# Will this change to a Trainium2 kernel pass its check?

The kernel runs 3 model parts in a row (bitnet, griffin, tinyllama) on the 8 cores of one Trainium2 chip. It is written with Tile and Bass and kept as a source tree under src/, which a build step joins into one file. The check builds it, runs it in the instruction-level simulator with the race detector on, and compares the outputs with a reference. The source before the change passes.

## The change

~~~diff
--- a/src/common/exchange.py
+++ b/src/common/exchange.py
@@ -28,6 +28,14 @@
         return sent
     def gather(self, every, mine, after=None):
         return self.send(every, mine, "R p f -> S p R f", after)
+    def scatter(self, every, mine, after=None):
+        sem = self.free.pop(0)
+        inc = self.cc.remote_dma_broadcast_einops(every, mine, remote_sem=sem, rearrange="R p S f -> S p R f")
+        if after is not None:
+            wait_for(self.tc, self.cc.last_trigger, after, "the landing bytes are free")
+        sent = self.cc.last_trigger
+        self.cc.wait_inc(sem, inc, acquire=[every])
+        return sent
     def stack(self, every, mine, after=None):
         return self.send(every, mine, "R p f -> S (R p) f", after)
 
--- a/src/griffin/down.py
+++ b/src/griffin/down.py
@@ -1,22 +1,29 @@
 from src.common.dims import ALU, CORES, P
 from src.common.matmul import Sum, Turns
-from src.griffin.config import FF_BLOCKS, T, TH, slot, tokens
-from src.griffin.up import hidden, landing
-def run(k, h, ready):
+from src.griffin.config import FF_BLOCKS, OWN_H, T, TH, slot, tokens
+from src.griffin.up import hidden
+def landing(k, h):
+    return k.ex.view("ex_a", OWN_H, h * CORES * OWN_H)
+def project(k, h):
     nc, ar = k.nc, k.ar
-    hid = landing(k, h)
-    ps = [ar.bank(f"g_down{h}", j, (P, TH), k.f32) for j in range(2)]
-    sums = [Sum(nc, p[:], CORES * FF_BLOCKS) for p in ps]
-    def part(i, j):
-        return [(ar.sb("g_wd")[:, FF_BLOCKS * r + i, j * P : j * P + P], hid[:, r, hidden(i)]) for r in range(CORES)]
-    for blocks in ((0, 1), (2, 3)):
-        for j in range(2):
-            for i in blocks:
-                sums[j].add(part(i, j))
-            if 3 in blocks:
-                y, x2 = ar.sb("g_y")[:, j * T : j * T + T][:, tokens(h)], ar.sb("g_x2")[:, slot(h)][:, j * TH : (j + 1) * TH]
-                nc.vector.tensor_tensor(y, ps[j][:], x2, ALU.add)
-                ready(k, j)
+    hid, mine = ar.sb(f"g_hid{h}"), ar.sb(f"g_part{h}")
+    for n in range(4):
+        ps = ar.bank(f"g_down{h}", n, (P, 4, TH), k.f32)
+        for i in range(4):
+            at = (4 * n + i) * P
+            Sum(nc, ps[:, i, :], FF_BLOCKS).add([(ar.sb("g_wd")[:, c, at : at + P], hid[:, hidden(c)]) for c in range(FF_BLOCKS)])
+        (nc.scalar.copy if n % 2 else nc.vector.tensor_copy)(mine[:, 2 * n : 2 * n + 2, :], ps[:].rearrange("p (s j) t -> p s (j t)", j=2))
+    k.marks[f"y1_{h}"] = k.ex.scatter(landing(k, h), mine[:])
+def collect(k, h, ready):
+    nc, ar = k.nc, k.ar
+    got = landing(k, h)
+    for j in range(2):
+        at = slice(j * TH, (j + 1) * TH)
+        ps = ar.bank("g_sum", 2 * h + j, (P, TH), k.f32)
+        Sum(nc, ps[:], CORES).add([(ar.sb("ident")[:], got[:, r, at]) for r in range(CORES)])
+        y = ar.sb("g_y")[:, j * T : j * T + T][:, tokens(h)]
+        nc.vector.tensor_tensor(y, ps[:], ar.sb("g_x2")[:, slot(h)][:, at], ALU.add)
+        ready(k, j)
 def rows(k, h):
     ar = k.ar
     ps = Turns(k.nc, ar, "g_rows").bank((P, 2 * P))
--- a/src/griffin/plan.py
+++ b/src/griffin/plan.py
@@ -1,7 +1,7 @@
 from src.common.arena import Item
 from src.common.dims import BF, CORES, F32, P
 from src.common.stages import B_DOWN, B_UP, G_DOWN, G_GATE, G_OUT, G_PROJ, G_UP, T_OUT
-from src.griffin.config import CHUNKS, FF_BLOCKS, FF_OWN, OWN, T, TAPS, TH
+from src.griffin.config import CHUNKS, D, FF_BLOCKS, FF_OWN, OWN, OWN_H, T, TAPS, TH
 ITEMS = [
     Item("g_wu", (P, CHUNKS, 256), BF, B_UP, G_PROJ),
     Item("g_wy", (P, CHUNKS, 256), BF, B_UP, G_PROJ),
@@ -10,7 +10,7 @@
     Item("g_wo", (P, CHUNKS, 256), BF, B_UP, G_OUT),
     Item("g_wg", (P, CHUNKS, FF_OWN), BF, B_DOWN, G_UP),
     Item("g_wm", (P, CHUNKS, FF_OWN), BF, B_DOWN, G_UP),
-    Item("g_wd", (P, CORES * FF_BLOCKS, 256), BF, B_DOWN, G_DOWN),
+    Item("g_wd", (P, FF_BLOCKS, D), BF, B_DOWN, G_DOWN),
     Item("g_col", (P, 32), F32, B_DOWN, G_DOWN),
     Item("g_xg", (P, OWN), BF, B_DOWN, G_PROJ),
     Item("g_sq", (P, OWN), BF, B_DOWN, G_OUT),
@@ -29,6 +29,8 @@
     Item("g_mix", (P, OWN), BF, G_GATE, G_OUT),
     Item("g_x2", (P, OWN), F32, G_OUT, G_DOWN),
     Item("g_x2g", (P, OWN), BF, G_OUT, G_UP),
+    Item("g_part0", (P, CORES, OWN_H), BF, G_UP, G_DOWN),
+    Item("g_part1", (P, CORES, OWN_H), BF, G_UP, G_DOWN),
     Item("g_hid0", (P, FF_BLOCKS * TH), BF, G_UP, G_DOWN),
     Item("g_hid1", (P, FF_BLOCKS * TH), BF, G_UP, G_DOWN),
     Item("g_y", (P, OWN), BF, G_DOWN, T_OUT),
@@ -37,6 +39,6 @@
 BANKS = {
     "g_stat": (5,), "g_conv": (5, 1), "g_proj0": (0, 1, 2, 3), "g_proj1": (4, 6, 7, 0),
     "g_gates0": (0, 1, 6, 7), "g_gates1": (2, 3, 4, 0), "g_out0": (1, 6), "g_out1": (2, 3),
-    "g_up0": (0, 1, 2, 3), "g_up1": (4, 6, 7, 0), "g_down0": (1, 2), "g_down1": (3, 5), "g_rows": (4,),
+    "g_up0": (0, 1, 2, 3), "g_up1": (4, 6, 7, 0), "g_down0": (1, 2), "g_down1": (3, 5), "g_sum": (0, 4, 6, 7), "g_rows": (4,),
 }
 
--- a/src/griffin/up.py
+++ b/src/griffin/up.py
@@ -4,8 +4,6 @@
 from src.griffin.proj import landed, sums
 def hidden(j):
     return slice(j * TH, (j + 1) * TH)
-def landing(k, h):
-    return k.ex.view("ex_a", FF_BLOCKS * TH) if h else k.ex.view("ex_b", FF_BLOCKS * TH, 4096)
 def run(k, h):
     ar, held = k.ar, []
     acts = landed(k.ex.view("ex_b", OWN), h)
@@ -25,7 +23,4 @@
         act = op("act", lambda e: e.activation(t[0][:], t[0][:], ACT.Gelu_apprx_tanh), gate)
         op("dve", lambda e: e.tensor_tensor(hid[:, hidden(j)], t[0][:], t[1][:], ALU.mult), up, act)
     k.chain.run([*t, rstd, hid, *ps], body)
-    if j % 2:
-        at = slice(hidden(j - 1).start, hidden(j).stop)
-        k.marks["hidb"] = k.ex.gather(landing(k, h)[:, :, at], hid[:, at])
 
--- a/src/main.py
+++ b/src/main.py
@@ -19,7 +19,8 @@
 def input_shard_spec():
     return {
         **{f"bitnet_w_{w}": (None, EIGHT) for w in ("k", "v", "gate", "up")},
-        **{f"griffin_{w}": (None, EIGHT) for w in ("taps", "w_y", "w_u", "w_r", "w_i", "w_o", "w_mgate", "w_mup", "w_mdown")},
+        **{f"griffin_{w}": (None, EIGHT) for w in ("taps", "w_y", "w_u", "w_r", "w_i", "w_o", "w_mgate", "w_mup")},
+        "griffin_w_mdown": (EIGHT, None),
         **{f"griffin_{v}": (EIGHT,) for v in ("g_a", "b_y", "b_u", "rate", "b_r", "b_i", "b_o", "g_m")},
         "tinyllama_g_a": (EIGHT,),
         "tinyllama_w_o": (None, EIGHT),
--- a/src/schedule.py
+++ b/src/schedule.py
@@ -73,7 +73,7 @@
     tables_of_all(k)
     down.run(k, enter.ready)
     k.nc.scalar.preload_act_table(ACT.Gelu_apprx_tanh)
-    consts.warm(k.nc, k.ar, "warm0", 12)
+    consts.warm(k.nc, k.ar, "warm0", 8)
 def griffin(k):
     for h in range(2):
         proj.run(k, h)
@@ -83,20 +83,20 @@
         gates.run(k, h)
     k.stream.run("g_wm", "g_wd", after="g_0")
     for h in range(2):
-        cache.turn_keys(k, range(4 * h, 4 * h + 4))
         if h == 0:
             consts.warm(k.nc, k.ar, "warm0", 10)
         g_out.run(k, h)
-    cache.turn_keys(k, range(8, 12))
+    cache.turn_keys(k)
     k.stream.run("t_wk1", "t_wv", "t_wq", "t_v", after="x2b_0")
     down.rows(k)
     down.send(k)
     for h in range(2):
         g_up.run(k, h)
+        g_down.project(k, h)
     t_load.double_keys(k)
-    g_down.run(k, 0, lambda k, j: None)
+    g_down.collect(k, 0, lambda k, j: None)
     g_down.rows(k, 0)
-    g_down.run(k, 1, t_enter.ready)
+    g_down.collect(k, 1, t_enter.ready)
     k.stream.run("t_wo", after="y1")
     k.sinks[0].store(k.outs[0])
     k.nc.scalar.preload_act_table(ACT.Exp)
~~~

## Review

The change replaces a gather of hidden blocks by a scatter of partial sums. How does Exchange allot views, semaphores and waits in src/common/exchange.py?

~~~text
$ cat -n src/common/exchange.py | sed -n '1,70p'
1	from src.common.arena import Item
2	from src.common.dims import BF, CORES, F32, GROUPS, P
3	from src.common.order import wait_for
4	from src.common.stages import LAST, LOAD
5	SENDS = 40
6	BUFFERS = {"ex_a": (P, 9216, BF), "ex_b": (P, 9216, BF), "ex_t": (48, 2560, BF), "ex_p0": (CORES, 320, F32), "ex_p1": (CORES, 512, F32)}
7	ITEMS = [Item(n, (p, c), t, LOAD, LAST) for n, (p, c, t) in BUFFERS.items()]
8	class Exchange:
9	    def __init__(self, tc, stack, arena):
10	        self.tc, self.scope, self.ar = tc, stack, arena
11	        self.bufs = [arena.sb(n)[:] for n in BUFFERS]
12	    def claim(self, buf):
13	        self.bufs.append(buf)
14	    def open(self):
15	        self.cc = self.scope.enter_context(self.tc.collective(replica_groups=GROUPS, shared_outs=self.bufs, sems=SENDS))
16	        self.free = list(self.cc.sems)
17	    def view(self, name, width, at=0, rows=None):
18	        buf = self.ar.sb(name)
19	        n = buf.shape[0] if rows is None else rows
20	        return buf[:n, at : at + CORES * width].rearrange("p (r f) -> p r f", r=CORES)
21	    def send(self, every, mine, pattern, after=None):
22	        sem = self.free.pop(0)
23	        inc = self.cc.remote_dma_broadcast_einops(every, mine, remote_sem=sem, repeat=pattern)
24	        if after is not None:
25	            wait_for(self.tc, self.cc.last_trigger, after, "the landing bytes are free")
26	        sent = self.cc.last_trigger
27	        self.cc.wait_inc(sem, inc, acquire=[every])
28	        return sent
29	    def gather(self, every, mine, after=None):
30	        return self.send(every, mine, "R p f -> S p R f", after)
31	    def stack(self, every, mine, after=None):
32	        return self.send(every, mine, "R p f -> S (R p) f", after)
~~~

Exchange.send pops a fresh semaphore per send from 40 (SENDS, line 5) and passes repeat=; the new scatter passes rearrange= instead; like send, it calls wait_for only when after is given. Where does the library define remote_dma_broadcast_einops, wait_inc and last_trigger?

~~~text
$ grep -rnE 'remote_dma_broadcast_einops|def wait_inc|last_trigger' lib/concourse
(library or docs, not printed)
~~~

The buffers ex_a and ex_b are 9216 columns wide (src/common/exchange.py line 6). Where in src/ is every view of ex_a or ex_b and every gather, stack or send?

~~~text
$ grep -rnE 'ex_a|ex_b|\.gather\(|\.stack\(|ex\.send\(|\.claim\(' src
src/griffin/gates.py:12:    sums(k, f"g_gates{h}", blocks, landed(k.ex.view("ex_b", OWN, 4096), h), leave)
src/griffin/gates.py:37:        k.marks[f"g_{h}"] = k.ex.gather(k.ex.view("ex_a", OWN)[:, :, slot(h)], mine)
src/griffin/proj.py:16:    every = k.ex.view("ex_b", OWN)
src/griffin/proj.py:57:    k.marks[f"u_{h}"] = k.ex.gather(k.ex.view("ex_b", OWN, 4096)[:, :, slot(h)], mine)
src/griffin/enter.py:14:    k.ex.stack(ar.sb("ex_p1")[:, at], part)
src/griffin/enter.py:15:    k.marks["y0"] = k.ex.gather(k.ex.view("ex_b", OWN)[:, :, at], ar.sb("g_xg")[:, at])
src/griffin/up.py:8:    return k.ex.view("ex_a", FF_BLOCKS * TH) if h else k.ex.view("ex_b", FF_BLOCKS * TH, 4096)
src/griffin/up.py:11:    acts = landed(k.ex.view("ex_b", OWN), h)
src/griffin/up.py:30:        k.marks["hidb"] = k.ex.gather(landing(k, h)[:, :, at], hid[:, at])
src/griffin/out.py:16:            k.marks[f"x2b_{h}"] = k.ex.gather(k.ex.view("ex_b", OWN)[:, :, slot(h)], mine)
src/griffin/out.py:19:    sums(k, f"g_out{h}", blocks, landed(k.ex.view("ex_a", OWN), h), leave)
src/griffin/out.py:22:    k.ex.stack(ar.sb("ex_p0")[:, tokens(h)], part)
src/common/rank0.py:15:        k.ex.claim(self.rows[:, :])
src/common/exchange.py:6:BUFFERS = {"ex_a": (P, 9216, BF), "ex_b": (P, 9216, BF), "ex_t": (48, 2560, BF), "ex_p0": (CORES, 320, F32), "ex_p1": (CORES, 512, F32)}
src/tinyllama/enter.py:12:        k.marks["y1"] = k.ex.gather(k.ex.view("ex_b", 2 * B), ar.sb("t_xg")[:].rearrange("p j b -> p (j b)"))
src/tinyllama/enter.py:15:        k.ex.stack(ar.sb("ex_p1")[:, :B], ar.sb("t_part")[:])
src/tinyllama/enter.py:19:    every = k.ex.view("ex_b", 2 * B).rearrange("p r (j b) -> p (r j) b", j=2)
src/tinyllama/out.py:7:    k.ex.gather(k.ex.view("ex_b", 4 * NB, MIX_AT), k.ar.sb("t_mixT")[:].rearrange("p m b -> p (m b)"))
src/tinyllama/out.py:10:    mix = k.ex.view("ex_b", 4 * NB, MIX_AT)
src/tinyllama/out.py:18:    k.ex.gather(k.ex.view("ex_b", 2 * B, OUT_AT), y[:].rearrange("p j b -> p (j b)"))
src/tinyllama/out.py:21:    got = k.ex.view("ex_b", 2 * B, OUT_AT)
src/bitnet/down.py:8:    hid, tail = k.ex.view("ex_a", FF_BLOCKS * T), k.ex.view("ex_t", T, rows=FF_TAIL)
src/bitnet/up.py:27:    acts = moving(k.ex.view("ex_b", OWN))
src/bitnet/up.py:28:    landing = k.ex.view("ex_a", FF_BLOCKS * T)
src/bitnet/up.py:48:    k.ex.gather(k.ex.view("ex_t", T, rows=FF_TAIL), ar.sb("b_hidt")[:])
src/bitnet/up.py:52:    k.marks[f"hid_{j}"] = k.ex.gather(landing[:, :, j * T : (j + 1) * T], hid)
src/bitnet/attend.py:73:            k.marks["mix"] = k.ex.gather(k.ex.view("ex_a", OWN)[:, :, PARTS[j]], k.ar.sb("b_mix")[:, PARTS[j]])
src/bitnet/qkv.py:13:    k.marks["kv"] = k.ex.gather(k.ex.view("ex_b", 6 * KV_OWN), own[:].rearrange("p b n -> p (b n)"))
src/bitnet/qkv.py:16:    got = k.ex.view("ex_b", 6 * KV_OWN).rearrange("p r (b s n) -> p b r s n", b=3, s=2)
src/bitnet/out.py:11:    every = k.ex.view("ex_a", OWN)
src/bitnet/out.py:13:    landing = k.ex.view("ex_b", OWN)
src/bitnet/out.py:18:        k.marks[f"x2_{j}"] = k.ex.gather(landing[:, :, PARTS[j]], x2g[j])
src/bitnet/out.py:31:    k.ex.stack(ar.sb("ex_p0")[:, :T], ar.sb("b_part")[:])
~~~

ex_a also takes the gather g_h (src/griffin/gates.py line 37) and feeds the product in src/griffin/out.py line 19, while old half 0 of hid landed in ex_b. When do those reads of ex_a occur against x2b_h?

~~~text
$ cat -n src/griffin/out.py | sed -n '1,50p'
1	from src.bitnet.blocks import parts
2	from src.common import norms
3	from src.common.dims import ACT, ALU
4	from src.griffin.config import D, EPS, OWN, TH, slot, tokens
5	from src.griffin.proj import landed, sums
6	def run(k, h):
7	    nc, ar = k.nc, k.ar
8	    y, mine = parts(ar.sb("b_y")), ar.sb("g_x2g")[:, slot(h)]
9	    sq = [ar.sb("g_sq")[:, slot(h)][:, j * TH : (j + 1) * TH] for j in range(2)]
10	    def leave(j, ps):
11	        at = slice(j * TH, (j + 1) * TH)
12	        x2 = ar.sb("g_x2")[:, slot(h)][:, at]
13	        nc.vector.scalar_tensor_tensor(x2, ps[:], k.cols.col("g_b_o", j), y[j][:, tokens(h)], ALU.add, ALU.add)
14	        nc.vector.tensor_scalar(mine[:, at], x2, k.cols.col("g_g_m", j), None, ALU.mult)
15	        if j == 1:
16	            k.marks[f"x2b_{h}"] = k.ex.gather(k.ex.view("ex_b", OWN)[:, :, slot(h)], mine)
17	        nc.scalar.activation(sq[j], x2, ACT.Square)
18	    blocks = [(ar.sb("g_wo"), j) for j in range(2)]
19	    sums(k, f"g_out{h}", blocks, landed(k.ex.view("ex_a", OWN), h), leave)
20	    part = ar.sb("g_part")[:, tokens(h)]
21	    norms.partial_sums(nc, ar, part, sq, "g_stat")
22	    k.ex.stack(ar.sb("ex_p0")[:, tokens(h)], part)
23	def rstd_sum(k, h):
24	    at = 18 + h
25	    norms.rstd_sum(k.nc, k.ar, [k.ar.sb("ex_p0")[:, tokens(h)]], k.ar.sb("g_col")[:, at : at + 1], TH, D, EPS, "g_stat")
26	def rstd_spread(k, h):
27	    at = 18 + h
28	    norms.rstd_spread(k.nc, k.ar, k.ar.sb(f"g_rstd{h}"), k.ar.sb("g_col")[:, at : at + 1], TH, "g_stat")
~~~

What is the order of stages in src/schedule.py from line 77 on, before and after the place where project would stand?

~~~text
$ cat -n src/schedule.py | sed -n '77,135p'
77	def griffin(k):
78	    for h in range(2):
79	        proj.run(k, h)
80	    k.nc.scalar.preload_act_table(ACT.Exp)
81	    k.stream.run("t_k", "g_wg", after="u_1")
82	    for h in range(2):
83	        gates.run(k, h)
84	    k.stream.run("g_wm", "g_wd", after="g_0")
85	    for h in range(2):
86	        cache.turn_keys(k, range(4 * h, 4 * h + 4))
87	        if h == 0:
88	            consts.warm(k.nc, k.ar, "warm0", 10)
89	        g_out.run(k, h)
90	    cache.turn_keys(k, range(8, 12))
91	    k.stream.run("t_wk1", "t_wv", "t_wq", "t_v", after="x2b_0")
92	    down.rows(k)
93	    down.send(k)
94	    for h in range(2):
95	        g_up.run(k, h)
96	    t_load.double_keys(k)
97	    g_down.run(k, 0, lambda k, j: None)
98	    g_down.rows(k, 0)
99	    g_down.run(k, 1, t_enter.ready)
100	    k.stream.run("t_wo", after="y1")
101	    k.sinks[0].store(k.outs[0])
102	    k.nc.scalar.preload_act_table(ACT.Exp)
103	def tinyllama(k):
104	    consts.warm(k.nc, k.ar, "warm7", 10)
105	    t_enter.mine(k)
106	    g_down.rows(k, 1)
107	    g_down.send(k)
108	    t_enter.rstd(k)
109	    t_qkv.queries(k)
110	    t_qkv.keys(k)
111	    t_qkv.values(k)
112	    k.sinks[1].store(k.outs[1])
113	    t_attend.run(k)
114	    t_out.send_mix(k)
115	    consts.warm(k.nc, k.ar, "warm7", 8)
116	    t_out.project(k)
117	    t_out.finish(k)
118	def run(k):
119	    with k.tc.manual_schedule():
120	        bitnet(k)
121	        griffin(k)
122	        tinyllama(k)
~~~

What does src/griffin/up.py read before it writes hid, and which remote arrivals does it therefore wait for?

~~~text
$ cat -n src/griffin/up.py | sed -n '1,40p'
1	from src.common.dims import ACT, ALU
2	from src.griffin.config import FF_BLOCKS, OWN, TH
3	from src.griffin.out import rstd_spread, rstd_sum
4	from src.griffin.proj import landed, sums
5	def hidden(j):
6	    return slice(j * TH, (j + 1) * TH)
7	def landing(k, h):
8	    return k.ex.view("ex_a", FF_BLOCKS * TH) if h else k.ex.view("ex_b", FF_BLOCKS * TH, 4096)
9	def run(k, h):
10	    ar, held = k.ar, []
11	    acts = landed(k.ex.view("ex_b", OWN), h)
12	    for j in range(FF_BLOCKS):
13	        sums(k, f"g_up{h}", [(ar.sb(w), j) for w in ("g_wg", "g_wm")], acts, lambda i, ps: held.append(ps), 2 * j)
14	        if j == 0:
15	            rstd_sum(k, h)
16	            continue
17	        if j == 1:
18	            rstd_spread(k, h)
19	            pair(k, h, 0, held[:2])
20	        pair(k, h, j, held[-2:])
21	def pair(k, h, j, ps):
22	    t, rstd, hid = [k.ar.next("g_tmp") for _ in range(2)], k.ar.sb(f"g_rstd{h}"), k.ar.sb(f"g_hid{h}")
23	    def body(op):
24	        gate, up = (op("dve", lambda e, i=i: e.tensor_tensor(t[i][:], ps[i][:], rstd[:], ALU.mult)) for i in range(2))
25	        act = op("act", lambda e: e.activation(t[0][:], t[0][:], ACT.Gelu_apprx_tanh), gate)
26	        op("dve", lambda e: e.tensor_tensor(hid[:, hidden(j)], t[0][:], t[1][:], ALU.mult), up, act)
27	    k.chain.run([*t, rstd, hid, *ps], body)
28	    if j % 2:
29	        at = slice(hidden(j - 1).start, hidden(j).stop)
30	        k.marks["hidb"] = k.ex.gather(landing(k, h)[:, :, at], hid[:, at])
~~~

x2b_0 and x2b_1 are sent on either side of a read of ex_a, and up(0) reads slot 0. The signature of wait_inc begins at line 727 of lib/concourse/tile.py. Which engine executes the wait of wait_inc, and what does acquire order?

~~~text
$ cat -n lib/concourse/tile.py | sed -n '727,806p'
(library or docs, not printed)
~~~

What follows wait_inc in lib/concourse/tile.py?

~~~text
$ cat -n lib/concourse/tile.py | sed -n '807,885p'
(library or docs, not printed)
~~~

The marker of wait_inc on one of the block's own semaphores, without block_collective, executes nothing itself, and scatter(0) needs x2b_0 but may not need x2b_1. How do landed, sums and slots divide ex_a and ex_b into halves, so that the overlap of scatter(0) with slot 1 can be computed?

~~~text
$ cat -n src/griffin/proj.py | sed -n '1,60p'
1	from src.common.dims import ACT, ALU, P
2	from src.common.matmul import Sum
3	from src.griffin.config import CHUNKS, OWN, T, TAPS, TH, slot, tokens
4	from src.griffin.enter import rstd_spread, rstd_sum
5	def landed(every, h):
6	    return [every[:, c // 2, slot(h)][:, (c % 2) * TH : (c % 2 + 1) * TH] for c in range(CHUNKS)]
7	def block(w, j, acts):
8	    return [(w[:, c, j * P : j * P + P], a) for c, a in enumerate(acts)]
9	def sums(k, banks, blocks, acts, leave, first=0):
10	    for i, (w, j) in enumerate(blocks):
11	        ps = k.ar.bank(banks, first + i, (P, TH), k.f32)
12	        Sum(k.nc, ps[:], len(acts)).add(block(w, j, acts))
13	        leave(i, ps)
14	def run(k, h):
15	    ar = k.ar
16	    every = k.ex.view("ex_b", OWN)
17	    acts = [every[:, c // 2, (c % 2) * T + h * TH : (c % 2) * T + h * TH + TH] for c in range(CHUNKS)]
18	    order = list(range(0, CHUNKS, 2)) + list(range(1, CHUNKS, 2))
19	    ps = [ar.bank(f"g_proj{h}", i, (P, TH), k.f32) for i in range(4)]
20	    all_sums = [Sum(k.nc, p[:], CHUNKS) for p in ps]
21	    ws = [(ar.sb(w), j) for w in ("g_wu", "g_wy") for j in range(2)]
22	    for i, (w, j) in enumerate(ws):
23	        all_sums[i].add([(w[:, c, j * P : j * P + P], acts[c]) for c in order[:8]])
24	    if h == 0:
25	        rstd_sum(k)
26	    for i, (w, j) in enumerate(ws):
27	        all_sums[i].add([(w[:, c, j * P : j * P + P], acts[c]) for c in order[8:]])
28	        if i == 1:
29	            if h == 0:
30	                rstd_spread(k)
31	            for b in range(2):
32	                u(k, h, b, ps[b])
33	        elif i > 1:
34	            side(k, h, i - 2, ps[i])
35	    convolve(k, h)
36	def scaled(k, h, ps):
37	    t = k.ar.next("g_tmp")
38	    k.nc.vector.tensor_tensor(t[:], ps[:], k.ar.sb("g_rstd")[:, tokens(h)], ALU.mult)
39	    return t
40	def u(k, h, j, ps):
41	    t = scaled(k, h, ps)
42	    pad = k.ar.sb("g_pad")[:, j, TAPS - 1 :]
43	    k.nc.scalar.activation(pad[:, tokens(h)], t[:], ACT.Identity, bias=k.cols.col("g_b_u", j))
44	def tap_matrices(k):
45	    for i in range(TAPS):
46	        for j in range(2):
47	            tap = k.cols.col("g_taps", 2 * i + j)
48	            k.nc.vector.tensor_scalar(k.ar.sb("g_diag")[:, i, j, :], k.ar.sb("ident")[:], tap, None, ALU.mult)
49	def convolve(k, h):
50	    nc, ar, at = k.nc, k.ar, tokens(h)
51	    ps = ar.bank("g_conv", h, (P, 2, TH), k.f32)
52	    mine = ar.sb("g_ub")[:, slot(h)]
53	    for j in range(2):
54	        pad = ar.sb("g_pad")[:, j, :]
55	        Sum(nc, ps[:, j, :], TAPS).add([(ar.sb("g_diag")[:, i, j, :], pad[:, h * TH + i : h * TH + i + TH]) for i in range(TAPS)])
56	    nc.scalar.copy(mine, ps[:].rearrange("p j t -> p (j t)"))
57	    k.marks[f"u_{h}"] = k.ex.gather(k.ex.view("ex_b", OWN, 4096)[:, :, slot(h)], mine)
58	    nc.vector.tensor_copy(ar.sb("g_u")[:, :, at], ps[:])
59	def zero_pad(k):
60	    k.nc.gpsimd.memset(k.ar.sb("g_pad")[:, :, : TAPS - 1], 0.0)
~~~

The names OWN_H, TH, slot and tokens are imported from src/griffin/config.py. What are their values?

~~~text
$ cat -n src/griffin/config.py | sed -n '1,40p'
1	T, D = 256, 2048
2	HALVES, TH = 2, 128
3	CHUNKS = D // 128
4	OWN = 2 * T
5	OWN_H = 2 * TH
6	EPS = 1e-6
7	TAPS = 4
8	RATE = 8.0
9	FF_OWN = 512
10	FF_BLOCKS = FF_OWN // 128
11	def tokens(h):
12	    return slice(h * TH, (h + 1) * TH)
13	def slot(h):
14	    return slice(h * OWN_H, (h + 1) * OWN_H)
~~~

src/schedule.py line 93 places down.send ahead of the up stage, and src/common/rank0.py line 15 claims rows as a shared buffer. Does the send of rows wait for or exchange messages with peers?

~~~text
$ cat -n src/common/rank0.py | sed -n '1,60p'
1	from concourse import mybir
2	from concourse.libnrt import PhysicalAddress, fabric_of
3	from src.common.dims import BF, CORES
4	from src.common.order import wait_for
5	NODE = 128
6	FABRIC = fabric_of("TRN2")
7	def _places():
8	    return {pa.to_logical(): pa for pa in map(PhysicalAddress.from_phys, range(NODE))}
9	def _mask(a, b):
10	    return FABRIC.reachable_engines(a.rid, a.se_id, b.rid, b.se_id)
11	class RowSink:
12	    def __init__(self, k, name, shape):
13	        self.k, self.places, self.sent = k, _places(), 0
14	        self.rows = k.nc.dram_tensor(name, list(shape), BF)
15	        k.ex.claim(self.rows[:, :])
16	    def send(self, pieces):
17	        self.sem = self.k.ex.free.pop(0)
18	        tc, cc = self.k.tc, self.k.ex.cc
19	        for arm in tc.SwitchCoreId([mybir.EngineType.Pool], n=NODE):
20	            rank = arm.logical % CORES
21	            to = self.places[arm.logical - rank]
22	            todo = pieces(rank, self.rows)
23	            for out, in_ in todo:
24	                cc.remote_dma(out, in_, remote_sem=self.sem, pid=to.pnc, routing_id=to.rid, dma_engine_mask=_mask(arm.pa, to))
25	        self.sent = len(todo)
26	    def store(self, out, after=None):
27	        k, to = self.k, self.places[0]
28	        total = self.sent * sum(_mask(self.places[r], to).bit_count() for r in range(CORES))
29	        with k.tc.If(k.core(k.nc.sync).id < 1):
30	            k.ex.cc.wait_inc(self.sem, total, acquire=[self.rows[:, :]])
31	            copy = k.nc.sync.dma_start(out=out[:, :], in_=self.rows[:, :])
32	            if after is not None:
33	                wait_for(k.tc, copy, k.marks[after], "the exchange goes first")
~~~

The scatter uses the word R p S f with a source indexed by the destination. The definition of the source layout is still open. How does lib/concourse/kernels/custom_comms/mesh.py use rearrange?

~~~text
$ grep -rnE 'rearrange|data_deps_only' lib/concourse/kernels/custom_comms/mesh.py
(library or docs, not printed)
~~~

The einops word matches the eight-core all-to-all form in mesh.py line 216. What stays open is the arena room, the bank lists and the granularity of Tile's overlap test. The question now is whether the check reports the overlap of scatter(0) with the ex_a reads of g_out(1).

## Verdict

1. The change replaces the gathers of hid by one scatter of partial sums per half; half 0 moves from ex_b at 4096 to ex_a at 0, and is sent before up(1).
2. Bytes: config.py gives OWN 512 and OWN_H 256. The ex_a view of out.py line 19 holds slot 1 of rank r at columns 512r+256 to 512r+512. scatter(0) fills 0 to 8*256 = 2048, so it covers slot 1 of ranks 0 to 3.
3. Before: half 1 of hid was sent into ex_a from within up(1), after its blocks 1 and 3, whose sums read x2b_1 of each peer; out.py lines 15 and 16 send x2b_1 after the g_out(1) sums. Half 0 went to ex_b.
4. Now: project(0) needs up(0), which reads slot 0 of ex_b and tokens(0) of ex_p0. A peer that has sent x2b_0 may still read slot 1 of ex_a. wait_inc on one of the block's own semaphores, without block_collective, executes nothing itself, and project passes scatter no after. Likely nothing orders the write with the peer's read.
5. Semaphores: each send pops its own slot; no count is shared.
6. Layout: the word matches mesh.py line 216.
7. Open: arena room for g_part0 and g_part1 (4096 bytes each), bank use of g_sum, the moved turn_keys, and whether Tile's overlap test is coarse enough to make up(0) wait for x2b_1. The race weighs most.

Forecast: data race.

## The check

~~~text
tile_stack_bitnet_griffin_tinyllama.py: 45 modules, 1673 lines
E   concourse.bass_interp.WorkerRaceCondition: Worker process crashed during simulation: 1 (exit code 1), 4 (exit code 1), 5 (exit code 1), 7 (exit code 1), 8 (exit code 1)
E   Worker 1 raised bass_rust.RaceCondition: Multi-core race on ex_a_1_100: prior op issued by core 0, current op issued by core 7 (detected on core 0)
E   WRITE(ex_a_1_100) without proper synchronization with prior op READ(ex_a_1_100) which is core 0 PE instruction #1873, but this WRITE is only synchronized with core 0 PE instructions through #1827.
E   Prior Instruction I-1949 :  PE Matmult out=[dt.float32@bank3_243_1942_set:[[128, 128], [1, 128]]] in=[dt.bfloat16@ex_a_1_100_set+1792:[[9216, 128], [1, 128]], dt.bfloat16@g_wo_171_1235_set+1664:[[4096, 128], [1, 128]]] start_tensor_calc=False stop_tensor_calc=False tile_size=(128, 128) tile_position=(0, 0) ldweights=False  layer=timed_kernel
E   Current Instruction I-3078 :  PL RemoteDMABroadcastHostgenTriggerAnt wait:S[Activation_88]>=83 out=[dt.bfloat16@ex_a_1_100_set:[[9216, 128], [1, 2048]]] in=[dt.bfloat16@g_part0_288_3005_set:[[2048, 128], [1, 2048]]] contiguous_bytes=512 remote_sem=147 remote_sem_name=collective_25_88 local_sem_update=SyncUpdate(sync_type='semaphore', id=174, ant_name='DMAHOSTGEN2_88', update_mode='sem-add-imm', update_value=16, update_reg=None) src_stride_d=512 src_stride_i=262144 src_stride_j=0 dst_stride_s=512 dst_stride_i=262144 dst_stride_j=0 dim_i=128 dim_j=1 dst_shared=False cce=0 cce_dtype=0 replica_group_size=8 port_peer_only=False  layer=timed_kernel
E   Prior READ AP: PhysicalAccessPattern(ap=[[9216, 128], [1, 128]], offset=1792, dtype=dt.bfloat16, dynamic_ap_info=None, memref='ex_a_1_100', memsetref='ex_a_1_100_set', shape_register=None, bass_ap=None)
E   Current WRITE AP: PhysicalAccessPattern(ap=[[9216, 128], [1, 256]], offset=1792, dtype=dt.bfloat16, dynamic_ap_info=None, memref='ex_a_1_100', memsetref='ex_a_1_100_set', shape_register=None, bass_ap=None)
E   Shadow view of prior READ:1493
E   Shadow view of current WRITE:1422
E   Prior Instruction Traceback:
E     File "test_sim_stack_bitnet_griffin_tinyllama.py", line 1161, in test_tile_stack_bitnet_griffin_tinyllama
E       _rtest()
E     File "test_sim_stack_bitnet_griffin_tinyllama.py", line 867, in test_tile_stack_bitnet_griffin_tinyllama
E       _ret = tile_stack_bitnet_griffin_tinyllama_kernel(tc, ins, outs)
E     File "src/main.py:34, in tile_stack_bitnet_griffin_tinyllama_kernel
E       schedule__run(common_kit__Kit(tc, stack, ins, outs, arena, {**bitnet_load__LOADS, **griffin_load__LOADS, **tinyllama_load__LOADS}))
E     File "src/schedule.py:121, in schedule__run
E       schedule__griffin(k)
E     File "src/schedule.py:88, in schedule__griffin
E       griffin_out__run(k, h)
E     File "src/griffin/out.py:19, in griffin_out__run
E       griffin_proj__sums(k, f"g_out{h}", blocks, griffin_proj__landed(k.ex.view("ex_a", griffin_config__OWN), h), leave)
E     File "src/griffin/proj.py:12, in griffin_proj__sums
E       common_matmul__Sum(k.nc, ps[:], len(acts)).add(griffin_proj__block(w, j, acts))
E     File "src/common/matmul.py:7, in add
E       self.nc.tensor.matmul(self.out, lhsT, rhs, start=self.done == 0, stop=self.done == self.n - 1)
E   Current Instruction Traceback:
E     File "test_sim_stack_bitnet_griffin_tinyllama.py", line 1161, in test_tile_stack_bitnet_griffin_tinyllama
E       _rtest()
E     File "test_sim_stack_bitnet_griffin_tinyllama.py", line 867, in test_tile_stack_bitnet_griffin_tinyllama
E       _ret = tile_stack_bitnet_griffin_tinyllama_kernel(tc, ins, outs)
E     File "src/main.py:34, in tile_stack_bitnet_griffin_tinyllama_kernel
E       schedule__run(common_kit__Kit(tc, stack, ins, outs, arena, {**bitnet_load__LOADS, **griffin_load__LOADS, **tinyllama_load__LOADS}))
E     File "src/schedule.py:121, in schedule__run
E       schedule__griffin(k)
E     File "src/schedule.py:95, in schedule__griffin
E       griffin_down__project(k, h)
E     File "src/griffin/down.py:16, in griffin_down__project
E       k.marks[f"y1_{h}"] = k.ex.scatter(griffin_down__landing(k, h), mine[:])
E     File "src/common/exchange.py:33, in scatter
...
E       trigger = self.tc.nc.gpsimd.remote_dma_broadcast_einops(
E     File "concourse/bass.py", line 830, in remote_dma_broadcast_einops
E   (The other workers' errors are in this exception's `raised`, and on stderr.)
1 failed
~~~

## Finding the cause

The check confirmed a multi-core race on ex_a: core 7 writes column 1792 while core 0 reads it in g_out(1). When does src/griffin/gates.py read ex_b from 4096 against the sending of g_h, as a candidate place for the landing?

~~~text
$ cat -n src/griffin/gates.py | sed -n '1,60p'
1	from src.common.dims import ACT, ALU
2	from src.griffin.config import OWN, TH, slot, tokens
3	from src.griffin.proj import landed, sums
4	def run(k, h):
5	    ar, got = k.ar, {}
6	    tiles = [ar.next("g_gate") for _ in range(2)]
7	    def leave(i, ps):
8	        got[i] = ps
9	        if i % 2:
10	            gates(k, h, i // 2, tiles[i // 2], got[i - 1], ps)
11	    blocks = [(ar.sb(w), j) for j in range(2) for w in ("g_wr", "g_wi")]
12	    sums(k, f"g_gates{h}", blocks, landed(k.ex.view("ex_b", OWN, 4096), h), leave)
13	    for j in range(2):
14	        k.nc.scalar.activation(tiles[j][:, 3, :], tiles[j][:, 3, :], ACT.Sqrt, bias=1.0)
15	        scan(k, h, j, tiles[j])
16	    k.nc.scalar.preload_act_table(ACT.Gelu_apprx_tanh if h else ACT.Exp)
17	def gates(k, h, j, t, r, i):
18	    nc, ar, c = k.nc, k.ar, k.ar.sb("g_col")
19	    tr, ti, keep, left, iu = (t[:, n, :] for n in range(5))
20	    f = c[:, 4 + j : 5 + j]
21	    nc.scalar.activation(tr, r[:], ACT.Tanh, bias=c[:, j : j + 1], scale=0.5)
22	    nc.scalar.activation(keep, tr, ACT.Exp, bias=f, scale=f)
23	    nc.scalar.activation(ti, i[:], ACT.Tanh, bias=c[:, 2 + j : 3 + j], scale=0.5)
24	    nc.vector.tensor_scalar(keep, keep, 1.0, None, ALU.min)
25	    nc.vector.scalar_tensor_tensor(left, keep, -1.0, keep, ALU.mult, ALU.mult)
26	    nc.vector.scalar_tensor_tensor(iu, ti, 1.0, ar.sb("g_u")[:, j, tokens(h)], ALU.add, ALU.mult)
27	def scan(k, h, j, t):
28	    nc, ar = k.nc, k.ar
29	    keep, left, iu, feed = (t[:, n, :] for n in range(2, 6))
30	    trail = ar.sb("g_trail")[:, j, :]
31	    nc.vector.scalar_tensor_tensor(feed, iu, 0.5, left, ALU.mult, ALU.mult)
32	    start = trail[:, TH - 1 : TH] if h else 0.0
33	    nc.vector.tensor_tensor_scan(trail[:, tokens(h)], keep, feed, start, ALU.mult, ALU.add)
34	    mine = ar.sb("g_mix")[:, slot(h)]
35	    nc.vector.tensor_tensor(mine[:, j * TH : (j + 1) * TH], trail[:, tokens(h)], ar.sb("g_side")[:, j, tokens(h)], ALU.mult)
36	    if j == 1:
37	        k.marks[f"g_{h}"] = k.ex.gather(k.ex.view("ex_a", OWN)[:, :, slot(h)], mine)
~~~

The u landing of ex_b at 4096 is a possible new place. Which columns of ex_b does the gather of the attention mix take later?

~~~text
$ cat -n src/tinyllama/out.py | sed -n '1,30p'
1	from src.common.dims import ALU, BF, CORES, P
2	from src.common.matmul import accumulate
3	from src.griffin.config import T
4	from src.tinyllama.config import B, D, FIRST, NB
5	MIX_AT, OUT_AT = 5120, 6144
6	def send_mix(k):
7	    k.ex.gather(k.ex.view("ex_b", 4 * NB, MIX_AT), k.ar.sb("t_mixT")[:].rearrange("p m b -> p (m b)"))
8	def project(k):
9	    nc, ar = k.nc, k.ar
10	    mix = k.ex.view("ex_b", 4 * NB, MIX_AT)
11	    acts = [mix[:, 2 * (c // 4) : 2 * (c // 4) + 2, (c % 4) * NB : (c % 4 + 1) * NB] for c in range(16)]
12	    y = ar.sb("t_yT")
13	    for j in range(2):
14	        ps = ar.bank("t_out", j, (P, B), k.f32)
15	        accumulate(nc, ps[:], [(ar.sb("t_wo")[:, c, j * P : j * P + P], a) for c, a in enumerate(acts)])
16	        x = ar.sb("g_y")[:, j * T + FIRST : j * T + T]
17	        nc.vector.tensor_tensor(y[:, j, :], ps[:], x, ALU.add)
18	    k.ex.gather(k.ex.view("ex_b", 2 * B, OUT_AT), y[:].rearrange("p j b -> p (j b)"))
19	def finish(k):
20	    nc, ar, out = k.nc, k.ar, k.outs[2]
21	    got = k.ex.view("ex_b", 2 * B, OUT_AT)
22	    for h in range(2):
23	        ps = ar.bank("t_out", 2 + h, (B, D // 2), BF)
24	        for i in range(8):
25	            c = 8 * h + i
26	            block = got[:, c // 2, (c % 2) * B : (c % 2 + 1) * B]
27	            nc.tensor.transpose(ps[:, i * P : i * P + P], block, ar.sb("ident")[:])
28	        y, at = ar.sb("t_y")[:, h, :], slice(h * D // 2, (h + 1) * D // 2)
29	        (nc.scalar.copy if h else nc.vector.tensor_copy)(y, ps[:])
30	        nc.sync.dma_start(out=out[:, at], in_=y)
~~~

src/tinyllama/out.py holds later users of ex_b. How is y1 sent after collect(1), and so what does it prove of the collect reads on each core?

~~~text
$ cat -n src/tinyllama/enter.py | sed -n '1,35p'
1	from concourse import bass
2	from src.common import norms
3	from src.common.dims import ACT, ALU
4	from src.griffin.config import T
5	from src.tinyllama.config import B, D, EPS, FIRST, NB
6	def ready(k, j):
7	    nc, ar = k.nc, k.ar
8	    y, at = ar.sb("g_y")[:, j * T + FIRST : j * T + T], slice(j * B, j * B + B)
9	    nc.vector.tensor_scalar(ar.sb("t_xg")[:, j, :], y, k.cols.col("t_g_a", j), None, ALU.mult)
10	    nc.scalar.activation(ar.sb("t_sq")[:, at], y, ACT.Square)
11	    if j == 1:
12	        k.marks["y1"] = k.ex.gather(k.ex.view("ex_b", 2 * B), ar.sb("t_xg")[:].rearrange("p j b -> p (j b)"))
13	        sq = [ar.sb("t_sq")[:, i * B : i * B + B] for i in range(2)]
14	        norms.partial_sums(nc, ar, ar.sb("t_part")[:], sq, "t_stat")
15	        k.ex.stack(ar.sb("ex_p1")[:, :B], ar.sb("t_part")[:])
16	def mine(k):
17	    nc, ar = k.nc, k.ar
18	    at = bass.ds(k.core(nc.vector).odd * NB, NB)
19	    every = k.ex.view("ex_b", 2 * B).rearrange("p r (j b) -> p (r j) b", j=2)
20	    nc.vector.tensor_copy(ar.sb("t_x")[:], every[:, :, at])
21	    nc.vector.tensor_copy(ar.sb("t_mine")[:], ar.sb("ex_p1")[:, at])
22	def rstd(k):
23	    col = k.ar.sb("t_stat")[:, 0:1]
24	    norms.rstd_sum(k.nc, k.ar, [k.ar.sb("t_mine")[:]], col, NB, D, EPS, "t_stat")
25	    norms.rstd_spread(k.nc, k.ar, k.ar.sb("t_rstd"), col, NB, "t_stat")
~~~

The views at MIX_AT and OUT_AT need their numbers. What are the values of MIX_AT, OUT_AT, B and NB?

~~~text
$ grep -rnE '(MIX_AT|OUT_AT|^B|^NB|, NB)\b.*=' src/tinyllama
src/tinyllama/config.py:1:B, D = 48, 2048
src/tinyllama/config.py:3:NB = B // 2
src/tinyllama/out.py:5:MIX_AT, OUT_AT = 5120, 6144
~~~

The printed output shows one race in full. Which other races and tensors do the remaining workers report in check.log?

~~~text
$ grep -rnE 'RaceCondition: |without proper sync|bad read|uninit' check.log
31:bass_rust.RaceCondition: Multi-core race on ex_a_1_100: prior op issued by core 3, current op issued by core 7 (detected on core 3)
99:bass_rust.RaceCondition: Multi-core race on ex_a_1_100: prior op issued by core 6, current op issued by core 7 (detected on core 6)
167:bass_rust.RaceCondition: Multi-core race on ex_a_1_100: prior op issued by core 4, current op issued by core 7 (detected on core 4)
235:bass_rust.RaceCondition: Multi-core race on ex_a_1_100: prior op issued by core 0, current op issued by core 7 (detected on core 0)
303:bass_rust.RaceCondition: Multi-core race on ex_a_1_100: prior op issued by core 7, current op issued by core 3 (detected on core 7)
369:E   concourse.bass_interp.WorkerRaceCondition: Worker process crashed during simulation: 1 (exit code 1), 4 (exit code 1), 5 (exit code 1), 7 (exit code 1), 8 (exit code 1)
370:E   Worker 1 raised bass_rust.RaceCondition: Multi-core race on ex_a_1_100: prior op issued by core 0, current op issued by core 7 (detected on core 0)
371:E   WRITE(ex_a_1_100) without proper synchronization with prior op READ(ex_a_1_100) which is core 0 PE instruction #1873, but this WRITE is only synchronized with core 0 PE instructions through #1827.
~~~

gates.py line 37 sends g_1 after the gates(1) sums and scans, MIX_AT is 5120 and OUT_AT 6144 in src/tinyllama/out.py, and check.log shows five races, all on ex_a; the prior access of the one printed in full is a PE read. The question for this run is whether ex_b from column 4096 is free when scatter(0) lands.

The message names a write of ex_a at column 1792 by core 7, through the scatter of g_part0 (exchange.py line 33, schedule.py line 95), unordered with a g_out(1) matmul on core 0 (out.py line 19) that reads rank 3, slot 1: 3*512 + 256 = 1792. The scatter puts sender 7 at 7*256 = 1792. The sender needs up(0), hence x2b_0 of its peers, which they send before g_out(1); x2b_1, sent after those reads, is not needed until up(1). The change's landing in down.py set this off, by placing half 0 in ex_a. ex_b from 4096 is free by then: its readers in gates(0) and gates(1) run before a peer sends g_1, and g_out(1), ahead of up(0) on PE, reads g_1.

~~~diff
--- a/src/griffin/down.py
+++ b/src/griffin/down.py
@@ -3,7 +3,7 @@
 from src.griffin.config import FF_BLOCKS, OWN_H, T, TH, slot, tokens
 from src.griffin.up import hidden
 def landing(k, h):
-    return k.ex.view("ex_a", OWN_H, h * CORES * OWN_H)
+    return k.ex.view("ex_b", OWN_H, 4096 + h * CORES * OWN_H)
 def project(k, h):
     nc, ar = k.nc, k.ar
     hid, mine = ar.sb(f"g_hid{h}"), ar.sb(f"g_part{h}")
~~~

The check likely passes. The two landings take columns 4096 to 8192 of ex_b, and the later gathers at 5120 and 6144 follow y1, which a core sends after its collect sums. The arena, the banks and the values were not worked through, so a second fault behind the race remains possible.

~~~text
tile_stack_bitnet_griffin_tinyllama.py: 45 modules, 1673 lines
Relative error of output 0 in the simulator: 5.188e-03
Relative error of output 1 in the simulator: 6.729e-03
Relative error of output 2 in the simulator: 6.807e-03
1 passed
~~~

## Why

The change lands scatter(0) in ex_a at columns 0 to 2048, where a peer's g_out(1) may still read slot 1 of ranks 0 to 3. The sender gets there through up(0), which reads x2b_0, and peers send x2b_0 before g_out(1). The run on the changed kernel raised RaceCondition on ex_a: core 7 writes column 1792, which core 0 reads in a g_out(1) matmul. With both landings moved to ex_b from column 4096, the check passed; neither half was moved alone. In the source before the change and in the version that passed, half 0 landed in ex_b from 4096, which peers read in gates before sending g_1, and the sender's g_out(1) reads g_1 ahead of up(0); in ex_a, x2b_0 did not show that a peer's g_out(1) had finished.

Read before the verdict: src/common/exchange.py:1-70, src/griffin/out.py:1-50, src/schedule.py:77-135, src/griffin/up.py:1-40, lib/concourse/tile.py:727-806, lib/concourse/tile.py:807-885, src/griffin/proj.py:1-60, src/griffin/config.py:1-40, src/common/rank0.py:1-60.
